# Will this change to a Trainium2 kernel pass its check?

The kernel runs 3 model parts in a row (gte, moonl, ernie) on the 8 cores of one Trainium2 chip. It is written with Tile and Bass and kept as a source tree under src/, which a build step joins into one file. The check builds it, runs it in the instruction-level simulator with the race detector on, and compares the outputs with a reference. The source before the change passes.

## The change

~~~diff
--- a/src/common/ffn.py
+++ b/src/common/ffn.py
@@ -2,7 +2,7 @@
 from src.common.mm import accumulate, cost
 LEAST = -44.0
 def buffers(lane, n, first, last):
-    return [(f"{lane}_ff_{x}{i}", (128, n), F32, first, last) for x, n in (("act", n), ("gate", 256)) for i in range(2)]
+    return [(f"{lane}_ff_{x}{i}", (128, n), F32, first, last) for x in ("act", "gate") for i in range(2)]
 def gelu_gate(cx, lane, gate, up, out):
     rows, n = gate.shape
     act = cx.new(f"{lane}_ff_act{cx.turn(lane + 'act', 2)}")[:rows, :n]
--- /dev/null
+++ b/src/common/gated.py
@@ -0,0 +1,55 @@
+from src.common.ctx import ACT, ALU
+from src.common.ffn import LEAST
+class Counter:
+    def __init__(self, engine, sem):
+        self.engine, self.sem, self.count = engine, sem, 0
+    def after(self, *waits):
+        for sem, value in waits:
+            self.engine.wait_ge(sem, value)
+        return self.engine
+    def did(self, instruction):
+        instruction.then_inc(self.sem, 1)
+        self.count += 1
+        return self.sem, self.count
+def gelu(pe, act, dve, m, gate, work):
+    mark = act.did(act.after((pe, 2 * m + 1)).activation(work[0], gate, ACT.Gelu_apprx_tanh))
+    return mark, mark, work[0]
+def silu(pe, act, dve, m, gate, work):
+    g, e = work
+    free = dve.did(dve.after((pe, 2 * m + 1)).tensor_scalar(g, gate, LEAST, None, ALU.max))
+    mark = act.did(act.after(free).activation(e, g, ACT.Exp, scale=-1.0))
+    mark = act.did(act.after(mark).activation(e, e, ACT.Ln, bias=1.0))
+    mark = act.did(act.after(mark).activation(e, e, ACT.Exp, scale=-1.0))
+    return free, mark, (g, e)
+def run(cx, tiles, n, wg, wu, rhs, hid, kind, works, reads):
+    nc, pipe = cx.nc, cx.pipe
+    banks = [cx.banks.get(b) for b in ("fa", "fa", "att", "att")]
+    act, dve = Counter(nc.scalar, pipe.act), Counter(nc.vector, pipe.dve)
+    done = {}
+    with cx.tc.tile_critical(name="hidden", done=done):
+        free, ready = {}, {}
+        def product(m):
+            mark, value = ready.pop(m)
+            rows = tiles[m]
+            if isinstance(value, tuple):
+                mark = dve.did(dve.after(mark).tensor_tensor(value[0], value[0], value[1], ALU.mult))
+                value = value[0]
+            up = banks[2 + m % 2][:rows, :n]
+            free["up", m] = dve.did(dve.after(mark, (pipe.pe, 2 * m + 2)).tensor_tensor(hid[:rows, m, :], value, up, ALU.mult))
+        for m, rows in enumerate(tiles):
+            for which, weights, bank in (("gate", wg, banks[m % 2]), ("up", wu, banks[2 + m % 2])):
+                if (which, m - 2) in free:
+                    nc.tensor.wait_ge(*free[which, m - 2])
+                for i, (lhsT, x) in enumerate(zip(weights(m), rhs)):
+                    step = nc.tensor.matmul(bank[:rows, :n], lhsT=lhsT, rhs=x, start=i == 0, stop=i == len(rhs) - 1)
+                step.then_inc(pipe.pe, 1)
+                if which == "gate":
+                    work = [t[:rows, :n] for t in works[m % 2]]
+                    free["gate", m], *ready_m = kind(pipe.pe, act, dve, m, banks[m % 2][:rows, :n], work)
+                    ready[m] = tuple(ready_m)
+                    if m:
+                        product(m - 1)
+        product(len(tiles) - 1)
+        used = banks + [hid] + [t for pair in works for t in pair]
+        done.update({(pipe.pe, 2 * len(tiles)): reads, (act.sem, act.count): used, (dve.sem, dve.count): used})
+
--- a/src/gte/ffn.py
+++ b/src/gte/ffn.py
@@ -1,4 +1,4 @@
-from src.common import ffn, mm, weights
+from src.common import ffn, gated, mm, weights
 from src.common.ctx import ACT
 from src.common.rsqrt import TABLES
 from src.gte.config import CHUNK, FF
@@ -10,7 +10,14 @@
     by_k = lambda w: lambda m: [w(k)[:, mm.column(m)] for k in range(6)]
     if c == 0:
         nc.scalar.preload_act_table(ACT.Gelu_apprx_tanh)
-    yield from ffn.hidden(cx, s, FF, CHUNK, by_k(wg), by_k(wu), [x[:, :, k, :] for k in range(6)], hid, ffn.gelu_gate)
+    args = by_k(wg), by_k(wu), [x[:, :, k, :] for k in range(6)]
+    if c == 0:
+        works = [[cx.new(f"a_ff_act{i}")] for i in range(2)]
+        reads = [cx.t(f"g_w{n}{i}") for n in "gu" for i in range(2)] + [cx.t("g_xga")]
+        gated.run(cx, FF, CHUNK, *args, hid, gated.gelu, works, reads)
+        yield 6 * mm.cost(CHUNK, 6), 0.8
+    else:
+        yield from ffn.hidden(cx, s, FF, CHUNK, *args, hid, ffn.gelu_gate)
     if c == 1:
         nc.scalar.preload_act_table_set(TABLES)
         cx.arena.passed.add("gelu")
--- a/src/moonl/ffn.py
+++ b/src/moonl/ffn.py
@@ -1,4 +1,4 @@
-from src.common import ffn, mm, weights
+from src.common import ffn, gated, mm, weights
 from src.moonl.config import CHUNK, FF
 def run(cx, c):
     nc, s = cx.nc, "ab"[c]
@@ -6,7 +6,14 @@
     hid, part = cx.t(f"m_hid{s}"), cx.t(f"m_part{s}")
     x = cx.t(f"m_h2g{s}")[:].rearrange("p r (k t) -> p r k t", k=8)
     by_k = lambda w: lambda m: [w(k)[:, m * 128 : m * 128 + FF[m]] for k in range(8)]
-    yield from ffn.hidden(cx, s, FF, CHUNK, by_k(wg), by_k(wu), [x[:, :, k, :] for k in range(8)], hid, ffn.silu_gate)
+    args = by_k(wg), by_k(wu), [x[:, :, k, :] for k in range(8)]
+    if c == 0:
+        works = [[cx.new(f"a_ff_{x}{i}") for x in ("gate", "act")] for i in range(2)]
+        reads = [cx.t(f"m_w{n}{i}") for n in "gu" for i in range(2)] + [cx.t("m_h2ga")]
+        gated.run(cx, FF, CHUNK, *args, hid, gated.silu, works, reads)
+        yield 6 * mm.cost(CHUNK, 8), 0.8
+    else:
+        yield from ffn.hidden(cx, s, FF, CHUNK, *args, hid, ffn.silu_gate)
     yield from ffn.down(cx, s, 8, FF, CHUNK, cx.t("m_wd0"), hid, part)
     yield 0.0, 0.5 + cx.xch.scatter(f"m_partg{s}", part[:].rearrange("p r k t -> p r (k t)"))
 
~~~

## Review

The diff makes gated.run wait on cx.pipe.pe, cx.pipe.act and cx.pipe.dve with counts that start at zero, and opens a tile_critical block. Where in src are these semaphores made, incremented, waited on or cleared, and which other blocks use tile_critical?

~~~text
$ grep -rnE 'pipe|tile_critical|then_inc|wait_ge|sem_clear|semaphore' src
src/main.py:5:from src.common.pipeline import Pipeline
src/main.py:24:    cx.arena, cx.stream, cx.pipe, cx.vec = Arena(schedule.TIMES), Stream(cx), Pipeline(cx), schedule.VECTORS
src/common/stream.py:11:        self.ring = [cx.tc.alloc_semaphore(f"stream{i}") for i in range(RING)]
src/common/stream.py:16:        with self.cx.tc.tile_critical(name=f"load_{name}", done={(sem, 16 * len(pairs)): [self.cx.t(name)]}):
src/common/stream.py:18:                (queue or self.cx.nc.sync).dma_start(out=dst, in_=src, max_dma_last_dim=cap).then_inc(sem, 16)
src/common/ffn.py:40:        cx.pipe.run("down", groups, ("fa", "fa", "att", "att"), n, put, [weights, hid], part)
src/common/pipeline.py:4:        self.pe, self.act, self.dve = (cx.tc.alloc_semaphore(f"pipe_{n}") for n in ("pe", "act", "dve"))
src/common/pipeline.py:13:        with self.cx.tc.tile_critical(name=name, done=done):
src/common/pipeline.py:18:                    nc.tensor.wait_ge(copiers[turns[behind]][2], turns[: behind + 1].count(turns[behind]))
src/common/pipeline.py:21:                step.then_inc(self.pe, 1)
src/common/pipeline.py:23:                engine.wait_ge(self.pe, m + 1)
src/common/pipeline.py:24:                copy(*put(m, ps)).then_inc(sem, 1)
~~~

The grep shows src/common/pipeline.py:4 making pe, act and dve, with Pipeline.run incrementing and waiting on the same three at lines 18 to 24, and src/common/ffn.py:40 calling it for the down product. How does Pipeline.run count from one block to the next, and what does its done map name?

~~~text
$ cat -n src/common/pipeline.py | sed -n '1,40p'
1	class Pipeline:
2	    def __init__(self, cx):
3	        self.cx = cx
4	        self.pe, self.act, self.dve = (cx.tc.alloc_semaphore(f"pipe_{n}") for n in ("pe", "act", "dve"))
5	    def run(self, name, groups, banks, columns, put, reads, out):
6	        nc, last = self.cx.nc, len(groups) - 1
7	        tiles = [self.cx.banks.get(bank) for bank in banks]
8	        copiers = ((nc.vector.tensor_copy, nc.vector, self.dve), (nc.scalar.copy, nc.scalar, self.act))
9	        turns = [m % 2 for m in range(last + 1)]
10	        done = {(self.pe, last + 1): list(reads)}
11	        for side, (_, _, sem) in enumerate(copiers):
12	            done[sem, turns.count(side)] = tiles + [out]
13	        with self.cx.tc.tile_critical(name=name, done=done):
14	            for m, pairs in enumerate(groups):
15	                ps = tiles[m % len(tiles)][:, :columns]
16	                behind = m - len(tiles)
17	                if behind >= 0:
18	                    nc.tensor.wait_ge(copiers[turns[behind]][2], turns[: behind + 1].count(turns[behind]))
19	                for i, (lhsT, rhs) in enumerate(pairs):
20	                    step = nc.tensor.matmul(ps, lhsT=lhsT, rhs=rhs, start=i == 0, stop=i == len(pairs) - 1)
21	                step.then_inc(self.pe, 1)
22	                copy, engine, sem = copiers[turns[m]]
23	                engine.wait_ge(self.pe, m + 1)
24	                copy(*put(m, ps)).then_inc(sem, 1)
~~~

Pipeline.run starts its counts at zero in each block, as Counter does, and lists reads, banks and out in done; nothing in it clears a semaphore. Where does the library define tile_critical, handle the done map and reset or rebase semaphores between blocks?

~~~text
$ grep -rnE 'tile_critical|sem_clear|\bdone\b|critical' lib/concourse
(library or docs, not printed)
~~~

Pipeline.run lines 10 to 12 show the old form of done; the diff hands gated.run works and reads beside ffn.hidden, whose body in src/common/ffn.py is not yet read. How does ffn.hidden allocate banks, gate buffers and waits for c equal to 1, and what buffer sizes does it declare?

~~~text
$ cat -n src/common/ffn.py | sed -n '1,50p'
1	from src.common.ctx import ACT, ALU, F32
2	from src.common.mm import accumulate, cost
3	LEAST = -44.0
4	def buffers(lane, n, first, last):
5	    return [(f"{lane}_ff_{x}{i}", (128, n), F32, first, last) for x, n in (("act", n), ("gate", 256)) for i in range(2)]
6	def gelu_gate(cx, lane, gate, up, out):
7	    rows, n = gate.shape
8	    act = cx.new(f"{lane}_ff_act{cx.turn(lane + 'act', 2)}")[:rows, :n]
9	    cx.nc.scalar.activation(act, gate, ACT.Gelu_apprx_tanh)
10	    yield
11	    cx.nc.vector.tensor_tensor(out, act, up(), ALU.mult)
12	def silu_gate(cx, lane, gate, up, out):
13	    nc = cx.nc
14	    rows, n = gate.shape
15	    i = cx.turn(lane + "act", 2)
16	    g, e = (cx.new(f"{lane}_ff_{x}{i}")[:rows, :n] for x in ("gate", "act"))
17	    nc.vector.tensor_scalar(g, gate, LEAST, None, ALU.max)
18	    nc.scalar.activation(e, g, ACT.Exp, scale=-1.0)
19	    nc.scalar.activation(e, e, ACT.Ln, bias=1.0)
20	    nc.scalar.activation(e, e, ACT.Exp, scale=-1.0)
21	    nc.vector.tensor_tensor(g, g, e, ALU.mult)
22	    yield
23	    nc.vector.tensor_tensor(out, g, up(), ALU.mult)
24	def hidden(cx, lane, tiles, n, wg, wu, rhs, hid, gate):
25	    for m, rows in enumerate(tiles):
26	        pg = cx.banks.get("f" + lane)
27	        accumulate(cx, pg[:rows, :n], list(zip(wg(m), rhs)))
28	        pu = []
29	        rest = gate(cx, lane, pg[:rows, :n], lambda: pu[0][:rows, :n], hid[:rows, m, :])
30	        next(rest)
31	        yield cost(n, len(rhs)), 0.0
32	        pu.append(cx.banks.get("f" + lane))
33	        accumulate(cx, pu[0][:rows, :n], list(zip(wu(m), rhs)))
34	        next(rest, None)
35	        yield cost(n, len(rhs)), 0.0 if m < len(tiles) - 1 else 0.8
36	def down(cx, lane, outs, tiles, n, weights, hid, part):
37	    put = lambda m, sums: (part[:, :, m, :], sums.rearrange("p (r t) -> p r t", r=8))
38	    groups = [[(weights[:rows, k, m * 128 : m * 128 + 128], hid[:rows, k, :]) for k, rows in enumerate(tiles)] for m in range(outs)]
39	    if lane == "a":
40	        cx.pipe.run("down", groups, ("fa", "fa", "att", "att"), n, put, [weights, hid], part)
41	        yield outs * cost(n, len(tiles)), 0.0
42	        return
43	    for m, pairs in enumerate(groups):
44	        ps = cx.banks.get("f" + lane)
45	        accumulate(cx, ps[:, :n], pairs)
46	        (cx.nc.scalar.copy if m % 2 else cx.nc.vector.tensor_copy)(*put(m, ps[:, :n]))
47	        yield cost(n, len(tiles)), 0.0
~~~

src/common/ffn.py:24-34 order each gate and up bank through cx.banks.get and traced instructions; line 5 places act at n columns and gate at 256. The library grep gave lib/concourse/tile_rust.pyi:849-854 for tile_critical and 302 for its record. What does the library state about done, semaphore resets and which accesses in the body are ordered?

~~~text
$ cat -n lib/concourse/tile_rust.pyi | sed -n '845,915p'
(library or docs, not printed)
~~~

The stub lines 849-855 give the signature of tile_critical but not the meaning of done or any reset. What do the pages in docs say of done=, the semaphore counts after a block, and which tiles the later readers must find in it?

~~~text
$ grep -rnE 'tile_critical.*done|done=|done\b.*(semaphore|tile|critical)|critical section.*(clear|zero|reset|count|engine)|tile_critical' docs
(library or docs, not printed)
~~~

The docs grep pointed to docs/trainium-docs/programming-models/02-tile.md lines 118 to 160, where Tile is said to leave the instructions of a body unordered among themselves and, with done=, counts are said to run from the entry. What exact rule covers a tile under several keys, and same-engine order of accesses in the body?

~~~text
$ cat -n docs/trainium-docs/programming-models/02-tile.md | sed -n '114,166p'
(library or docs, not printed)
~~~

Lines 147-157 say that with done= counts run from the entry and that a body instruction is made to wait for earlier work on its tensors, while line 118 leaves the order inside the body to the kernel. Open hazards: in gelu the ACT write of works[m % 2] for tile m waits only for pe 2m+1, not for the DVE product of tile m-2; widened gate buffers may overlap; reads may omit a tensor. How many tiles do FF have, what is CHUNK, and who calls buffers?

~~~text
$ grep -rnE '\bFF\b|\bCHUNK\b|buffers\(|_ff_|"att"|"fa"|"fb"' src
src/main.py:25:    cx.arena.add(schedule.buffers())
src/gte/config.py:2:CHUNK, OWN, HEAD = 320, 40, 8
src/gte/config.py:3:FF = [128, 128, 128]
src/gte/front.py:4:from src.gte.config import CHUNK, OWN, spread
src/gte/front.py:46:    cols = slice(c * CHUNK, (c + 1) * CHUNK)
src/gte/front.py:48:    mm.accumulate(cx, ps[:, :CHUNK], [(cx.t(f"g_w{n}")[:, k, 0:128], xT[:, k, cols]) for k in range(6)])
src/gte/front.py:49:    cx.nc.scalar.activation(cx.t(f"g_{n}plain")[:, cols], ps[:, :CHUNK], ACT.Identity, bias=cx.t("g_bcol")[:, mm.column("qk".index(n), 1)])
src/gte/front.py:52:    cols = slice(c * CHUNK, (c + 1) * CHUNK)
src/gte/front.py:55:    ps = cx.banks.get("att")
src/gte/front.py:56:    mm.accumulate(cx, ps[:, :CHUNK], [(cx.swap32[:], plain[:, cols])])
src/gte/front.py:58:    nc.vector.tensor_tensor(b[:, cols], ps[:, :CHUNK], sin[:, cols], ALU.mult)
src/gte/front.py:64:    mine = bass.ds((cx.pid % 2) * CHUNK, CHUNK)
src/gte/front.py:88:    product(cx, "k", 0, "fa")
src/gte/front.py:89:    product(cx, "k", 1, "fa")
src/gte/front.py:91:    product(cx, "q", 0, "fb")
src/gte/front.py:93:    product(cx, "q", 1, "fb")
src/gte/attn.py:4:from src.gte.config import CHUNK, SCALE, TOKENS
src/gte/attn.py:15:        softmax.probs(cx, "att", k[:, mm.column(j)], q, shifts, SCALE, p[:, j, :])
src/gte/attn.py:16:        yield mm.cost(CHUNK, 2), 0.0
src/gte/attn.py:36:    yield from unit(cx, OWN, q[:, 0:CHUNK], shifts, 0, "sa", nrm, later)
src/gte/attn.py:42:    nc.vector.tensor_scalar(flat(mixa, slice(0, 128)), ps[:, :CHUNK], keep[:, 0:1], bias[:, 0:1], ALU.mult, ALU.add)
src/gte/attn.py:43:    nc.vector.tensor_scalar(flat(mixb, slice(64, 128)), ps[64:128, :CHUNK], keep[64:128, 1:2], bias[64:128, 1:2], ALU.mult, ALU.add)
src/gte/attn.py:55:    yield from unit(cx, OWN, q[:, CHUNK:TOKENS], shifts, 2, "sb", nrm)
src/gte/attn.py:57:    cx.nc.vector.tensor_scalar(mixb[0:64].rearrange("p s a -> p (s a)"), ps[0:64, :CHUNK], cx.t("g_bcol")[0:64, 2:3], None, ALU.add)
src/gte/plan.py:4:def buffers():
src/gte/plan.py:23:        rows += weights.buffers(f"g_w{n}", k, m, per, "boot", "gf_b")
src/gte/plan.py:45:        rows += norms.buffers(s, 8, 40, "go_a", "eu") + ffn.buffers(s, 320, "gf_a", "eu")
src/gte/ffn.py:4:from src.gte.config import CHUNK, FF
src/gte/ffn.py:13:    yield from ffn.hidden(cx, s, FF, CHUNK, by_k(wg), by_k(wu), [x[:, :, k, :] for k in range(6)], hid, ffn.gelu_gate)
src/gte/ffn.py:17:    yield from ffn.down(cx, s, 6, FF, CHUNK, cx.t("g_wd0"), hid, part)
src/ernie/config.py:3:FF = [128, 128, 128]
src/ernie/attn.py:23:    pt = cx.banks.get("att")
src/ernie/attn.py:42:    pz, po = cx.banks.get("att"), cx.banks.get("att")
src/ernie/plan.py:3:def buffers():
src/ernie/plan.py:9:        rows += weights.buffers(f"e_w{n}", k, m, per, first, last)
src/ernie/ffn.py:4:from src.ernie.config import FF, KT, SEQS
src/ernie/ffn.py:9:    pa, pb = cx.banks.get("fa"), cx.banks.get("fa")
src/ernie/ffn.py:12:        for m in range(len(FF)):
src/ernie/ffn.py:19:        mm.accumulate(cx, ps[:, mm.column(m, SEQS)], [(wd(k)[:, mm.column(m)], hid[:, k, :]) for k in range(len(FF))])
src/ernie/cache.py:8:            ps = cx.banks.get("att", BF)
(82 lines in all)
~~~

src/gte/config.py:2-3 give CHUNK 320 and three FF tiles, so work set 0 is used by tiles 0 and 2, which keeps the ACT-over-DVE hazard open; src/gte/plan.py:45 calls ffn.buffers with 320, widening gate from 256. Where do main.py's Arena, cx.new, cx.t and cx.banks.get place tiles and check room?

~~~text
$ grep -rnE 'class |def |alloc_sbuf|alloc_psum|raise |assert |ffn\.buffers' src/common
src/common/mm.py:2:def cost(n, count):
src/common/mm.py:4:def accumulate(cx, out, pairs):
src/common/mm.py:8:def column(i, width=128):
src/common/mm.py:10:def halves(n):
src/common/ctx.py:9:class Ctx:
src/common/ctx.py:10:    def __init__(self, tc, ins, outs):
src/common/ctx.py:14:    def t(self, name):
src/common/ctx.py:18:    def new(self, name):
src/common/ctx.py:21:    def turn(self, name, n):
src/common/ctx.py:24:    def stage(self, name, *steps):
src/common/ctx.py:30:    def later(self, store):
src/common/ctx.py:32:    def store(self):
src/common/ctx.py:35:    def mark(self, name):
src/common/ctx.py:38:    def after(self, *stages):
src/common/arena.py:5:class Arena:
src/common/arena.py:6:    def __init__(self, times):
src/common/arena.py:8:    def add(self, rows):
src/common/arena.py:11:            assert name not in self.specs and begin <= end, name
src/common/arena.py:14:    def apart(self, a, b):
src/common/arena.py:17:    def solve(self):
src/common/arena.py:22:        assert self.top <= LIMIT, f"the plan needs {self.top} bytes of {LIMIT}"
src/common/arena.py:23:    def fit(self, names):
src/common/arena.py:33:    def before(self, name):
src/common/arena.py:36:    def holders(self, name):
src/common/arena.py:38:    def tile(self, name):
src/common/arena.py:39:        assert not self.holders(name), f"{name} begins while its bytes hold {self.holders(name)}"
src/common/home.py:4:def physical(logical):
src/common/home.py:6:def send(cx, handle, sem, dest, mine):
src/common/home.py:15:def only(cx, work):
src/common/banks.py:12:class Banks:
src/common/banks.py:13:    def __init__(self, pool):
src/common/banks.py:15:    def get(self, cls, dtype=F32):
src/common/stream.py:8:class Stream:
src/common/stream.py:9:    def __init__(self, cx):
src/common/stream.py:13:    def load(self, name, pairs, queue=None, cap=None):
src/common/stream.py:20:    def due(self, *names):
src/common/stream.py:23:    def want(self, name, pairs):
src/common/stream.py:25:    def want_rows(self, name, src):
src/common/stream.py:27:    def fence(self, dest, latency):
src/common/stream.py:30:    def pump(self):
(84 lines in all)
~~~

The grep points to src/common/arena.py:5-39, which packs the specs, asserts top against LIMIT at line 22 and refuses a held tile at line 39. The open hazard here is four gate buffers of 320 columns for 256 in the plan. How does solve place them, and does a tile's earlier life end on a waited access or on a name list?

~~~text
$ cat -n src/common/arena.py | sed -n '1,60p'
1	from math import prod
2	from src.common.ctx import F32, I32
3	LIMIT = 212_832
4	REST = 1.0
5	class Arena:
6	    def __init__(self, times):
7	        self.times, self.specs, self.offsets, self.passed = times, {}, {}, set()
8	    def add(self, rows):
9	        for name, shape, dtype, first, last in rows:
10	            begin, end = self.times[first][0], self.times[last][1]
11	            assert name not in self.specs and begin <= end, name
12	            size = prod(shape[1:]) * (4 if dtype in (F32, I32) else 2)
13	            self.specs[name] = (list(shape), dtype, begin, end, -(-size // 32) * 32, last)
14	    def apart(self, a, b):
15	        (_, _, f, l, _, _), (_, _, g, m, _, _) = self.specs[a], self.specs[b]
16	        return l + REST < g or m + REST < f
17	    def solve(self):
18	        size, span = (lambda n: self.specs[n][4]), (lambda n: self.specs[n][3] - self.specs[n][2])
19	        keys = [lambda n, a=a: (-size(n) * (span(n) + a), -size(n)) for a in (1, 5, 20, 60, 200)]
20	        keys += [lambda n: (-span(n), -size(n)), lambda n: (self.specs[n][2], -span(n)), lambda n: (-self.specs[n][3], -span(n))]
21	        self.top, self.offsets = min((self.fit(sorted(self.specs, key=key)) for key in keys), key=lambda fit: fit[0])
22	        assert self.top <= LIMIT, f"the plan needs {self.top} bytes of {LIMIT}"
23	    def fit(self, names):
24	        offsets = {}
25	        for name in names:
26	            size, spot = self.specs[name][4], 0
27	            for lo, hi in sorted((at, at + self.specs[o][4]) for o, at in offsets.items() if not self.apart(o, name)):
28	                if spot + size <= lo:
29	                    break
30	                spot = max(spot, hi)
31	            offsets[name] = spot
32	        return max(offsets[n] + self.specs[n][4] for n in names), offsets
33	    def before(self, name):
34	        lo, hi, first = self.offsets[name], self.offsets[name] + self.specs[name][4], self.specs[name][2]
35	        return [o for o, s in self.specs.items() if s[3] < first and self.offsets[o] < hi and lo < self.offsets[o] + s[4]]
36	    def holders(self, name):
37	        return [o for o in self.before(name) if self.specs[o][5] not in self.passed]
38	    def tile(self, name):
39	        assert not self.holders(name), f"{name} begins while its bytes hold {self.holders(name)}"
40	        shape, dtype = self.specs[name][:2]
41	        return self.live.tile(shape, dtype, name=name, tag=name, offset=self.offsets[name])
~~~

The memory margin stays open. The other live hazard is inside the body, and lines 118 and 166 of 02-tile.md leave the body to the kernel. Which numbered rules there cover a scratch tile that one engine writes again after another engine read it, and tensors that done leaves out?

~~~text
$ cat -n docs/trainium-docs/programming-models/02-tile.md | sed -n '166,204p'
(library or docs, not printed)
~~~

Rule 2 at line 169 leaves the order of body instructions to waits and drains in the body, which covers the gelu scratch hazard; tensors left out of done are covered at line 160. The diff lists weights g_wg and g_wu halves plus g_xga in reads. Which tiles do the wg, wu and x of src/gte/ffn.py read, and is x the tile g_xga for c 0?

~~~text
$ cat -n src/gte/ffn.py | sed -n '1,22p'
1	from src.common import ffn, mm, weights
2	from src.common.ctx import ACT
3	from src.common.rsqrt import TABLES
4	from src.gte.config import CHUNK, FF
5	def run(cx, c):
6	    nc, s = cx.nc, "ab"[c]
7	    wg, wu = (weights.tiles(cx, f"g_w{n}") for n in "gu")
8	    hid, part = cx.t(f"g_hid{s}"), cx.t(f"g_part{s}")
9	    x = cx.t(f"g_xg{s}")[:].rearrange("p r (k t) -> p r k t", k=6)
10	    by_k = lambda w: lambda m: [w(k)[:, mm.column(m)] for k in range(6)]
11	    if c == 0:
12	        nc.scalar.preload_act_table(ACT.Gelu_apprx_tanh)
13	    yield from ffn.hidden(cx, s, FF, CHUNK, by_k(wg), by_k(wu), [x[:, :, k, :] for k in range(6)], hid, ffn.gelu_gate)
14	    if c == 1:
15	        nc.scalar.preload_act_table_set(TABLES)
16	        cx.arena.passed.add("gelu")
17	    yield from ffn.down(cx, s, 6, FF, CHUNK, cx.t("g_wd0"), hid, part)
18	    yield 0.0, 0.6 + cx.xch.scatter(f"g_partg{s}", part[:].rearrange("p r k t -> p r (k t)"))
~~~

The last lines show that wg and wu come from weights.tiles of g_wg and g_wu and that x for c 0 is g_xga, the names listed in reads; whether two halves are the complete set was not read. The gelu scratch rewrite has no wait for the product that reads the scratch; the arena's margin stays open. How does the check of the changed kernel come out?

## Verdict

1. The change moves the gate and up products of chunk a from ffn.hidden, whose accesses Tile orders, into one tile_critical with done. By 02-tile.md:118 and rule 2 at line 169 the order of the body's instructions among themselves is left to the kernel.
2. Counts: pe, act and dve are shared with src/common/pipeline.py:4-24, but 02-tile.md:147 and 157 count from the entry and hold increments for the previous section. Closed.
3. PSUM banks: gate m waits for free gate m-2, and up m waits for free up m-2. Closed.
4. silu scratch: DVE writes g behind its own product m-2, and ACT writes e after that DVE mark. Ordered by DVE's queue and the mark.
5. gelu scratch: src/gte/config.py:3 has three tiles, so tiles 0 and 2 share works[0]. The ACT write of tile 2 waits for pe 5 alone. Ahead of it on PE, gate 2 waits for act 1, and up 0 and up 1 wait for no product. The DVE product of tile 0 reads works[0] after act 1 and pe 2, and neither ACT nor PE waits for its mark before the rewrite. Formerly cx.new and Tile ordered this (src/common/ffn.py:6-11).
6. Open: the gate buffers grow from 256 to 320 columns, and the margin under src/common/arena.py:22 was not seen; nor were the holders at line 39 or all weight tiles behind reads.
7. Step 5 weighs most: likely the detector reports a data race.

Forecast: data race.

## The check

~~~text
tile_stack_gte_moonl_ernie.py: 48 modules, 1520 lines
E   concourse.bass_interp.WorkerRaceCondition: Worker process crashed during simulation: 1 (exit code 1), 2 (exit code 1), 3 (exit code 1), 4 (exit code 1), 5 (exit code 1), 6 (exit code 1), 7 (exit code 1), 8 (exit code 1)
E   Worker 1 raised bass_rust.RaceCondition: Single-core race (core 0)
E   WRITE(a_ff_act0_1068) without proper synchronization with prior op READ(a_ff_act0_1068) which is DVE instruction #107, but this WRITE is only synchronized with DVE instructions through #89.
E   Prior Instruction I-1100 : DVE TensorTensor wait:S[pipe_pe]>=2 out=[dt.bfloat16@g_hida_1065_set:[[960, 128], [1, 320]]] in=[dt.float32@a_ff_act0_1068_set:[[320, 128], [1, 320]], dt.float32@ps5_1072_set:[[512, 128], [1, 320]]] op=AluOpType.mult  update:S[pipe_dve]++1 layer=timed_kernel
E   Current Instruction I-1115 : ACT Activation wait:S[pipe_pe]>=5 out=[dt.float32@a_ff_act0_1068_set:[[320, 128], [1, 320]]] in=[dt.float32@ps0_1070_set:[[512, 128], [1, 320]], 0, 1, 0] func=ActivationFunctionType.Gelu_apprx_tanh  update:S[pipe_act]++1 layer=timed_kernel
E   Prior READ AP: PhysicalAccessPattern(ap=[[320, 128], [1, 320]], offset=0, dtype=dt.float32, dynamic_ap_info=None, memref='a_ff_act0_1068', memsetref='a_ff_act0_1068_set', shape_register=None, bass_ap=None)
E   Current WRITE AP: PhysicalAccessPattern(ap=[[320, 128], [1, 320]], offset=0, dtype=dt.float32, dynamic_ap_info=None, memref='a_ff_act0_1068', memsetref='a_ff_act0_1068_set', shape_register=None, bass_ap=None)
E   Shadow view of prior READ:684
E   Shadow view of current WRITE:684
E   Prior Instruction Traceback:
E     File "test_sim_stack_gte_moonl_ernie.py", line 1161, in test_tile_stack_gte_moonl_ernie
E       _rtest()
E     File "test_sim_stack_gte_moonl_ernie.py", line 867, in test_tile_stack_gte_moonl_ernie
E       _ret = tile_stack_gte_moonl_ernie_kernel(tc, ins, outs)
E     File "src/main.py:35, in tile_stack_gte_moonl_ernie_kernel
E       schedule__run(cx)
E     File "src/schedule.py:88, in schedule__run
E       common_weave__weave([
E     File "src/common/weave.py:17, in common_weave__weave
E       step = next(lane, None)
E     File "src/common/weave.py:30, in common_weave__chain
E       yield from stage
E     File "src/schedule.py:50, in schedule__lane
E       yield from stage("gf_" + s, gte_ffn__run(cx, c))
E     File "src/common/ctx.py:27, in stage
E       yield from part
E     File "src/gte/ffn.py:17, in gte_ffn__run
E       common_gated__run(cx, gte_config__FF, gte_config__CHUNK, *args, hid, common_gated__gelu, works, reads)
E     File "src/common/gated.py:51, in common_gated__run
E       product(m - 1)
E     File "src/common/gated.py:38, in product
E       free["up", m] = dve.did(dve.after(mark, (pipe.pe, 2 * m + 2)).tensor_tensor(hid[:rows, m, :], value, up, common_ctx__ALU.mult))
E   Current Instruction Traceback:
E     File "test_sim_stack_gte_moonl_ernie.py", line 1161, in test_tile_stack_gte_moonl_ernie
E       _rtest()
E     File "test_sim_stack_gte_moonl_ernie.py", line 867, in test_tile_stack_gte_moonl_ernie
E       _ret = tile_stack_gte_moonl_ernie_kernel(tc, ins, outs)
E     File "src/main.py:35, in tile_stack_gte_moonl_ernie_kernel
E       schedule__run(cx)
E     File "src/schedule.py:88, in schedule__run
...
E     File "src/common/gated.py:15, in common_gated__gelu
E       mark = act.did(act.after((pe, 2 * m + 1)).activation(work[0], gate, common_ctx__ACT.Gelu_apprx_tanh))
E   caused by RuntimeError: in instruction I-1115: OpDebugInfo(OpDebugInfoData { op_name: None, tensorizer_id: None, filename: Some("tile_stack_gte_moonl_ernie.py"), lineno: Some(655), bass_funcname: Some("common_gated__gelu"), kernel_name: Some("test_tile_stack_gte_moonl_ernie:timed_kernel"), 
E   (The other workers' errors are in this exception's `raised`, and on stderr.)
1 failed
~~~

## Finding the cause

The run reports a race on a_ff_act0: the ACT write of tile 2 is not ordered with the DVE read by tile 0's product, as in step 5. The silu path rewrites g on DVE right behind its own read. What do the pages in docs say of a write after a read on one engine inside a body?

~~~text
$ grep -rnE 'same engine|same-engine|WAR\b|write.after.read|in-order|in order.*engine|without proper synchronization|race detector' docs
(library or docs, not printed)
~~~

src/moonl/ffn.py runs the silu form of gated.run and was not read. How many FF tiles and which CHUNK does moonl have, and which plan row gives its gate buffers?

~~~text
$ grep -rnE 'FF|CHUNK|ff\.buffers|ffn\.buffers' src/moonl
src/moonl/config.py:2:CHUNK, OWN = 256, 32
src/moonl/config.py:3:FF = [128, 128, 96]
src/moonl/attn.py:2:from src.moonl.config import CHUNK, SCALE
src/moonl/attn.py:10:        yield mm.cost(CHUNK, 2), 0.0
src/moonl/attn.py:29:    cx.nc.vector.tensor_copy(mix[:].rearrange("p s a -> p (s a)"), ps[:, :CHUNK])
src/moonl/ffn.py:2:from src.moonl.config import CHUNK, FF
src/moonl/ffn.py:8:    by_k = lambda w: lambda m: [w(k)[:, m * 128 : m * 128 + FF[m]] for k in range(8)]
src/moonl/ffn.py:13:        gated.run(cx, FF, CHUNK, *args, hid, gated.silu, works, reads)
src/moonl/ffn.py:14:        yield 6 * mm.cost(CHUNK, 8), 0.8
src/moonl/ffn.py:16:        yield from ffn.hidden(cx, s, FF, CHUNK, *args, hid, ffn.silu_gate)
src/moonl/ffn.py:17:    yield from ffn.down(cx, s, 8, FF, CHUNK, cx.t("m_wd0"), hid, part)
src/moonl/qkv.py:3:from src.moonl.config import CHUNK
src/moonl/qkv.py:8:    cols = slice(c * CHUNK, (c + 1) * CHUNK)
src/moonl/qkv.py:11:        mm.accumulate(cx, ps[:, :CHUNK], [(cx.t("m_wqr")[:, i, k, :], h[:, :, k, :]) for k in range(8)])
src/moonl/qkv.py:12:        nc.vector.tensor_tensor(cx.t(f"m_q{i}{c}")[:], ps[:, :CHUNK], cx.t(f"m_tab{i}")[:, cols], ALU.mult)
src/moonl/qkv.py:13:        yield mm.cost(CHUNK, 8), 0.0
src/moonl/qkv.py:18:    mm.accumulate(cx, ps[:, :CHUNK], [(wl[:, k, 0], low[:, :, k, :]) for k in range(2)])
src/moonl/qkv.py:22:        nc.scalar.copy(kt[nope, cols], ps[nope, :CHUNK])
src/moonl/qkv.py:24:    yield mm.cost(CHUNK, 2), 0.4
src/moonl/prep.py:4:from src.moonl.config import CHUNK, LAYOUT, OWN
src/moonl/prep.py:27:        nc.vector.tensor_copy(own[:, mm.column(c, OWN)], full[:, bass.ds(cx.pid * OWN + CHUNK * c, OWN)])
~~~

Moonl has three FF tiles of 128, 128 and 96 rows and CHUNK 256; the grep gave no plan row for its gate buffers. The write of g after its read on DVE in silu stays open. Does a wait of ACT for the product of tile m-2 clear the reported race?

The message names a WRITE of a_ff_act0 by ACT (I-1115, wait pipe_pe >= 5), not ordered with the DVE product I-1100, which reads the same tile after pipe_pe >= 2. src/common/gated.py hands works[m % 2] to kind, so gelu tiles 0 and 2 share a_ff_act0. gelu waits for pe 2m+1 only. Gate 2 on PE waits only for the gate's own act mark 1, and up 1 ahead of it waits for no product, as ("up", -1) is absent. So pe 5 can be reached, and ACT can overwrite, while DVE still reads for tile 0. The change's new gelu function set this off by dropping the ordering that Tile gave src/common/ffn.py:6-11; free["up", 0] is kept for the PE bank and not awaited by ACT.

~~~diff
--- a/src/common/gated.py
+++ b/src/common/gated.py
@@ -44,6 +44,8 @@
                     step = nc.tensor.matmul(bank[:rows, :n], lhsT=lhsT, rhs=x, start=i == 0, stop=i == len(rhs) - 1)
                 step.then_inc(pipe.pe, 1)
                 if which == "gate":
+                    if m > 1:
+                        act.after(free["up", m - 2])
                     work = [t[:rows, :n] for t in works[m % 2]]
                     free["gate", m], *ready_m = kind(pipe.pe, act, dve, m, banks[m % 2][:rows, :n], work)
                     ready[m] = tuple(ready_m)
~~~

ACT now waits for the dve mark of product m-2 before it writes the shared scratch again, and that product depends on nothing later on ACT, so no cycle arises. The reported race should go and the check likely passes; the silu path on DVE is the remaining doubt.

~~~text
tile_stack_gte_moonl_ernie.py: 48 modules, 1522 lines
E   concourse.bass_interp.WorkerRaceCondition: Worker process crashed during simulation: 1 (exit code 1), 2 (exit code 1), 3 (exit code 1), 4 (exit code 1), 5 (exit code 1), 6 (exit code 1), 7 (exit code 1), 8 (exit code 1)
E   Worker 1 raised bass_rust.RaceCondition: Single-core race (core 0)
E   WRITE(a_ff_gate0_2463) without proper synchronization with prior op READ(a_ff_gate0_2463) which is DVE instruction #222, but this WRITE is only synchronized with DVE instructions through #221.
E   Prior Instruction I-2517 : DVE TensorTensor wait:S[pipe_pe]>=14 out=[dt.bfloat16@m_hida_2461_set:[[768, 128], [1, 256]]] in=[dt.float32@a_ff_gate0_2463_set:[[320, 128], [1, 256]], dt.float32@ps5_2469_set:[[512, 128], [1, 256]]] op=AluOpType.mult  update:S[pipe_dve]++1 layer=timed_kernel
E   Current Instruction I-2537 : DVE TensorScalarPtr wait:S[pipe_pe]>=17 out=[dt.float32@a_ff_gate0_2463_set:[[320, 96], [1, 256]]] in=[dt.float32@ps0_2467_set:[[512, 96], [1, 256]], -44] op0=AluOpType.max reverse0=False op1=AluOpType.bypass reverse1=False apply_transpose=False is_tensor_scalar_addr=False is_scalar_tensor_tensor=False is_tensor_tensor_scan=False negate_second_output=False  update:S[pipe_dve]++1 layer=timed_kernel
E   Prior READ AP: PhysicalAccessPattern(ap=[[320, 128], [1, 256]], offset=0, dtype=dt.float32, dynamic_ap_info=None, memref='a_ff_gate0_2463', memsetref='a_ff_gate0_2463_set', shape_register=None, bass_ap=None)
E   Current WRITE AP: PhysicalAccessPattern(ap=[[320, 96], [1, 256]], offset=0, dtype=dt.float32, dynamic_ap_info=None, memref='a_ff_gate0_2463', memsetref='a_ff_gate0_2463_set', shape_register=None, bass_ap=None)
E   Shadow view of prior READ:1455
E   Shadow view of current WRITE:1499
E   Prior Instruction Traceback:
E     File "test_sim_stack_gte_moonl_ernie.py", line 1161, in test_tile_stack_gte_moonl_ernie
E       _rtest()
E     File "test_sim_stack_gte_moonl_ernie.py", line 867, in test_tile_stack_gte_moonl_ernie
E       _ret = tile_stack_gte_moonl_ernie_kernel(tc, ins, outs)
E     File "src/main.py:35, in tile_stack_gte_moonl_ernie_kernel
E       schedule__run(cx)
E     File "src/schedule.py:88, in schedule__run
E       common_weave__weave([
E     File "src/common/weave.py:17, in common_weave__weave
E       step = next(lane, None)
E     File "src/common/weave.py:30, in common_weave__chain
E       yield from stage
E     File "src/schedule.py:59, in schedule__lane
E       yield from stage("mf_" + s, moonl_ffn__run(cx, c))
E     File "src/common/ctx.py:27, in stage
E       yield from part
E     File "src/moonl/ffn.py:13, in moonl_ffn__run
E       common_gated__run(cx, moonl_config__FF, moonl_config__CHUNK, *args, hid, common_gated__silu, works, reads)
E     File "src/common/gated.py:53, in common_gated__run
E       product(m - 1)
E     File "src/common/gated.py:38, in product
E       free["up", m] = dve.did(dve.after(mark, (pipe.pe, 2 * m + 2)).tensor_tensor(hid[:rows, m, :], value, up, common_ctx__ALU.mult))
E   Current Instruction Traceback:
E     File "test_sim_stack_gte_moonl_ernie.py", line 1161, in test_tile_stack_gte_moonl_ernie
E       _rtest()
E     File "test_sim_stack_gte_moonl_ernie.py", line 867, in test_tile_stack_gte_moonl_ernie
E       _ret = tile_stack_gte_moonl_ernie_kernel(tc, ins, outs)
E     File "src/main.py:35, in tile_stack_gte_moonl_ernie_kernel
E       schedule__run(cx)
E     File "src/schedule.py:88, in schedule__run
...
E     File "src/common/gated.py:19, in common_gated__silu
E       free = dve.did(dve.after((pe, 2 * m + 1)).tensor_scalar(g, gate, common_ffn__LEAST, None, common_ctx__ALU.max))
E   caused by RuntimeError: in instruction I-2537: OpDebugInfo(OpDebugInfoData { op_name: None, tensorizer_id: None, filename: Some("tile_stack_gte_moonl_ernie.py"), lineno: Some(659), bass_funcname: Some("common_gated__silu"), kernel_name: Some("test_tile_stack_gte_moonl_ernie:timed_kernel"), 
E   (The other workers' errors are in this exception's `raised`, and on stderr.)
1 failed
~~~

The first patch cleared the race on a_ff_act0: the run went past the gte section and now reports a_ff_gate0 in the moonl section, where DVE rewrites g behind its own read. This answers the open silu question. Does the same wait given to DVE as well clear this race?

The message names a WRITE of a_ff_gate0 by the DVE tensor_scalar I-2537 (wait pipe_pe >= 17, gated.py:19), against the READ by DVE product I-2517 (wait pipe_pe >= 14, gated.py:38). The pe numbers carry an entry count of 12, so these are pe 5 of tile 2 and pe 2 of tile 0. moonl has three FF tiles, so tiles 0 and 2 share works[0]. The write is synchronized through DVE instruction 221, one short of the read, 222: the detector did not take queue order as enough for this pair, and no wait in the body orders it. Step 4 of the verdict wrongly closed this by DVE's queue. silu waits for pe 2m+1 only before it rewrites g, and the earlier patch made ACT wait, not DVE.

~~~diff
--- a/src/common/gated.py
+++ b/src/common/gated.py
@@ -45,7 +45,8 @@
                 step.then_inc(pipe.pe, 1)
                 if which == "gate":
                     if m > 1:
-                        act.after(free["up", m - 2])
+                        for counter in (act, dve):
+                            counter.after(free["up", m - 2])
                     work = [t[:rows, :n] for t in works[m % 2]]
                     free["gate", m], *ready_m = kind(pipe.pe, act, dve, m, banks[m % 2][:rows, :n], work)
                     ready[m] = tuple(ready_m)
~~~

DVE waits for its own product mark of tile m-2, which stands ahead of that wait in its queue, so no cycle arises. Both writers of the scratch, DVE for g and ACT for act and e, are then ordered behind the product. The check likely passes.

~~~text
tile_stack_gte_moonl_ernie.py: 48 modules, 1523 lines
Relative error of output 0 in the simulator: 3.766e-03
Relative error of output 1 in the simulator: 6.464e-03
Relative error of output 2 in the simulator: 7.943e-03
1 passed
~~~

## Why

In src/common/gated.py, tiles 0 and 2 share works[0]. In gelu, ACT rewrote a_ff_act0 after waiting for pipe_pe alone, and nothing ordered that write behind tile 0's DVE product; the first run reported this race. An ACT wait for free["up", m - 2] removed that report, and the next run named a_ff_gate0 in silu, which DVE rewrote behind its own read. With the same wait on DVE too, the check passed. The runs do not isolate whether silu needs the ACT wait.

The verdict was right, but step 4 slipped: DVE's queue order did not satisfy the race detector, which counted the write as synchronized through instruction 221 when the read was 222.

In these runs, both reported scratch rewrites raced without a wait for the reading product's mark, even on one engine, and held with it.

Read before the verdict: src/common/pipeline.py:1-40, src/common/ffn.py:1-50, lib/concourse/tile_rust.pyi:845-915, docs/trainium-docs/programming-models/02-tile.md:114-166, src/common/arena.py:1-60, docs/trainium-docs/programming-models/02-tile.md:166-204, src/gte/ffn.py:1-22.
